# Will this change to a Trainium2 kernel pass its check?

The kernel runs 3 model parts in a row (siglip, confl, internlm) on the 8 cores of one Trainium2 chip. It is written with Tile and Bass and kept as a source tree under src/, which a build step joins into one file. The check builds it, runs it in the instruction-level simulator with the race detector on, and compares the outputs with a reference. The source before the change passes.

## The change

~~~diff
--- a/src/common/attn.py
+++ b/src/common/attn.py
@@ -15,9 +15,10 @@
         if i >= 2:
             nc.tensor.wait_ge(pp, i - 1)
         nc.tensor.matmul(A.f32(i % 2, 512), lhsT=q[h][:, t * 128 : (t + 1) * 128], rhs=k[h], start=True, stop=True).then_inc(ss, 1)
-    def exponent(i):
+    def maximum(i):
         nc.vector.wait_ge(ss, i + 1)
         nc.vector.tensor_reduce(nm[:, i : i + 1], A.f32(i % 2, 512), axis=AX.X, op=OP.max, negate=True).then_inc(mx, 1)
+    def exponent(i):
         nc.scalar.wait_ge(mx, i + 1)
         if i >= 3:
             nc.scalar.wait_ge(tt, i - 2)
@@ -71,8 +72,9 @@
         **tensors["fill"],
     }
     with e.tc.tile_critical(done=done):
-        score(0)
-        score(1)
+        for i in range(2):
+            score(i)
+            maximum(i)
         exponent(0)
         for i in range(8):
             fill(i)
@@ -80,6 +82,7 @@
                 exponent(i + 1)
             if i + 2 < 8:
                 score(i + 2)
+                maximum(i + 2)
             turn(i)
             if i >= 1 and (i - 1) % 4 == 3:
                 empty(i - 1)
--- a/src/confl/attn.py
+++ b/src/confl/attn.py
@@ -20,14 +20,13 @@
     nc.gpsimd.memset(s.v[:, :, :, DH : DH + 1], 1.0)
     nc.gpsimd.memset(s.PT[:, :, :, 0:PAD], 1.0)
     nc.gpsimd.memset(s.PT[:, :, :, 512 + PAD :], 1.0)
-    q = [s.qk[h * DH : (h + 1) * DH, 0, :] for h in range(2)]
-    k = [s.qk[h * DH : (h + 1) * DH, 1, :] for h in range(2)]
+    q, k = [s.q0[:], s.q1[:]], [s.k[:], s.k[:]]
     fill = Fill(e)
     def send(h, n):
         return [(0, WW, s.mixs[0:WW, 4 * n : 4 * n + 4, h * DH : (h + 1) * DH])]
     windows = [(4 + w // 4, w % 4, 4, 64 * w, WW) for w in range(8)]
     tensors = {
-        "qk": [s.qk], "small": s.small, "send": [s.mixs],
+        "qk": [s.q0, s.q1, s.k], "small": s.small, "send": [s.mixs],
         "fill": {(fill.pe, 1): aps(s.vT, e.c.ident_b) + banks(e, 5), (fill.sem, 1): aps(s.v) + banks(e, 5)},
     }
     attn.attention(e, "cf_attn", q, k, s.v, s.P, s.PT, s.small[:, 0:8], s.small[:, 16:32], send, DH, PAD, windows, fill, tensors)
--- a/src/confl/plan.py
+++ b/src/confl/plan.py
@@ -32,14 +32,16 @@
     "hall1": (ACT + 13312, [128, 8, 4 * W], BF),
     **{f"hid{m}": (ACT + 22528 + 1024 * m, [128, 512], BF) for m in range(4)},
     "rall": (ACT + 18432, [128, 8, W], F32),
-    "xm": (ACT + 50464 - 32, [128, K, W], BF),
+    "xm": (ACT + 50432, [128, K, W], BF),
     "cb": (ACT + 51456, [128, K, W], BF),
     **{f"send{i}": (ACT + 27648 + 3072 * i, [128, 8, 192 if i < 2 else 128], BF) for i in range(3)},
     **{f"recv{i}": (ACT + 36864 + 3072 * i, [128, 8, 192 if i < 2 else 128], BF) for i in range(3)},
     "hs": (ACT + 17408, [128, K, 14], F32),
     "halo": (ACT + 22528, [128, 10, K, 14], F32),
     "qraw": (ACT + 27648, [128, 2, 512], BF),
-    "qk": (ACT + 29696, [128, 2, 512], BF),
+    "k": (ACT + 29696, [128, 512], BF),
+    "q0": (ACT + 30720, [128, 512], BF),
+    "q1": (ACT + 48416, [128, 512], BF),
     "t1": (ACT + 31744, [128, 2, 512], BF),
     "t2": (ACT + 36864, [128, 2, 512], BF),
     "v": (ACT + 40960, [128, 4, 2, 65], BF),
--- a/src/confl/qkv.py
+++ b/src/confl/qkv.py
@@ -22,13 +22,15 @@
     for h, every in ((s.h0, s.hall0), (s.h1, s.hall1)):
         e.X.gather(every[:], h[:].rearrange("p k t -> p (k t)"))
     e.X.gather(s.rall[:], e.c.rs[:, 0:W])
+    e.nc.gpsimd.memset(s.q0[64:128, :], 0.0)
+    e.nc.gpsimd.memset(s.q1[0:64, :], 0.0)
 def qkv(e):
     nc, s, A = e.nc, e.cf, e.A
     pe, dv, ac = sems(e, "pe", "dv", "ac")
     order = ((1, "b_k", 1.0, s.qraw[:, 1, :]), (0, "b_q", SCALE, s.qraw[:, 0, :]), (2, "b_vln", 1.0, s.vT[:]))
     done = {
         (pe, 5): aps(s.wqkv, s.hall0, s.hall1, e.c.rotT, s.qraw) + banks(e, 3, 4, 5, 6, 7), (pe, 6): aps(e.c.ones_b) + banks(e, 2), (ac, 3): aps(s.qraw, s.vT, s.cols2) + banks(e, 3, 4, 5),
-        (dv, 9): aps(s.rall, s.qraw, s.t1, s.t2, s.cos, s.sin, s.qk) + banks(e, 3, 4, 5, 6, 7),
+        (dv, 6): aps(s.k), (dv, 9): aps(s.q0), (dv, 10): aps(s.rall, s.qraw, s.t1, s.t2, s.cos, s.sin, s.q1) + banks(e, 3, 4, 5, 6, 7),
     }
     with e.tc.tile_critical(done=done):
         for half, hall in enumerate((s.hall0, s.hall1)):
@@ -52,6 +54,7 @@
             nc.vector.wait_ge(pe, 4 + n)
             nc.vector.tensor_tensor(s.t2[:, i, :], A.f32(6 + n, 512), s.sin[:], OP.mult).then_inc(dv, 1)
             nc.vector.wait_ge(dv, 3 * n + 5)
-            nc.vector.tensor_tensor(s.qk[:, i, :], s.t1[:, i, :], s.t2[:, i, :], OP.add).then_inc(dv, 1)
+            for rows, out in ((slice(0, 64), s.q0), (slice(64, 128), s.q1)) if n else ((slice(0, 128), s.k),):
+                nc.vector.tensor_tensor(out[rows, :], s.t1[rows, i, :], s.t2[rows, i, :], OP.add).then_inc(dv, 1)
         busy(e, 2, 7).then_inc(pe, 1)
 
--- a/src/internlm/attn.py
+++ b/src/internlm/attn.py
@@ -10,7 +10,7 @@
     ps, turned = A.f32(5, 2, B), A.f32(6, 2, B)
     done = {
         (pe, 2): aps(*s.KT, s.qT, s.st, e.c.ident_f) + banks(e, 5, 6), (ac, 3): aps(s.pf, *s.stats) + banks(e, 6),
-        (dv, 12): aps(s.st, s.pf, s.pb, s.pdiag, e.c.ident_f, *s.stats) + banks(e, 5, 6),
+        (dv, 9): aps(s.pb), (dv, 12): aps(s.st, s.pf, s.pdiag, e.c.ident_f, *s.stats) + banks(e, 5, 6),
     }
     with e.tc.tile_critical(done=done):
         for b in range(B):
--- a/src/schedule.py
+++ b/src/schedule.py
@@ -42,6 +42,7 @@
     e.stream.after(e.cf.hall1)
     cf_load.weights_out(e)
     il_load.angles(e)
+    cache.load_keys(e, range(0, 4))
     cf_ffn.first(e)
     cf_load.diagonals(e, range(5, 8))
     keep_warm(e, 6, 8)
@@ -53,7 +54,6 @@
     cf_load.weights_pw1(e, 0)
     cf_load.weights_pw1(e, 1)
     cf_load.weights_pw2(e)
-    cache.load_keys(e, range(0, 8))
     cf_qkv.qkv(e)
     cf_attn.attention(e)
     cf_proj.window(e)
@@ -61,7 +61,7 @@
     cf_proj.project(e)
     e.stream.after(e.cf.mixr)
     cf_load.weights_ffn2(e)
-    cache.load_keys(e, range(8, 16))
+    cache.load_keys(e, range(4, 10))
     conv.gate(e)
     il_load.weights_qkv(e)
     cache.load_values(e, range(2, 3))
@@ -79,6 +79,8 @@
     cf_ffn.second(e)
     cache.turn_keys(e, range(7, 10))
     cf_ffn.total(e)
+    e.stream.after(e.cf.recv2)
+    cache.load_keys(e, range(10, 16))
     cf_out.output(e)
     cf_out.turned(e)
     cache.turn_keys(e, range(10, 16))
@@ -92,7 +94,7 @@
     cf_out.store(e)
     il_attn.scores(e)
     il_attn.mix(e)
-    keep_warm(e, 7, 10)
+    keep_warm(e, 7, 15)
     il_out.output(e)
 def run(e):
     siglip(e)
--- a/src/siglip/attn.py
+++ b/src/siglip/attn.py
@@ -33,8 +33,8 @@
 def attention(e):
     nc, s = e.nc, e.sg
     nc.gpsimd.memset(s.v[:, :, :, DH : DH + 1], 1.0)
-    q = [s.qk[0:DH, h, :] for h in range(2)]
-    k = [s.qk[0:DH, 2 + h, :] for h in range(2)]
+    q = [s.qk[:, h, :] for h in range(2)]
+    k = [s.qk[:, 2 + h, :] for h in range(2)]
     fill = Fill(e)
     def send(h, n):
         out = s.mixs[:].rearrange("p (t a) f -> p t a f", a=2)
--- a/src/siglip/load.py
+++ b/src/siglip/load.py
@@ -8,6 +8,7 @@
     full = [(i["siglip_" + n][:], 9, 128) for n in ("g_a", "b_a", "b_o", "g_m", "b_m", "b_down", "b_v")]
     up = i["siglip_b_up"]
     e.nc.gpsimd.memset(s.rows[:], 0.0)
+    e.nc.vector.memset(s.qk[:], 0.0)
     e.stream.rows(s.rows, [*full, (up[0:512], 4, 128), (up[512:538], 1, 26), (i["siglip_b_q"][:], 2, 72), (i["siglip_b_k"][:], 2, 72)], "act")
     runs = "(p j) f -> p j f"
     e.stream.load(s.wqkv, [(s.wqkv[:, :, j * 144 : (j + 1) * 144], i["siglip_w_" + n].rearrange(runs, j=K)) for j, n in enumerate("qkv")])
~~~

## Review

The diff replaces the conformer tensor qk by k, q0 and q1 in src/confl/plan.py and writes the offset of xm as 50432 instead of 50464 - 32, the same byte. Which tensors lie at the byte ranges of q0, q1, k and xm in this memory plan, and how large are they?

~~~text
$ cat -n src/confl/plan.py | sed -n '1,80p'
1	from src.common.arena import ACT, BF, CONST, F32, MID, W_A, W_B, W_C
2	from src.confl.config import K, W, WW
3	PLAN = {
4	    "rows": (MID + 8448, [128, 128], BF),
5	    "rows2": (W_C + 22528, [128, 128], BF),
6	    "rows3": (MID + 8704, [128, 128], BF),
7	    "cst": (MID + 8960, [128, 2, 4, 32], BF),
8	    "rep": (MID + 9472, [128, 2, 4, 128], BF),
9	    "cols": (CONST + 2432, [128, 128], F32),
10	    "cols2": (CONST + 2944, [128, 36], F32),
11	    "b16": (CONST + 5664, [128, 128], BF),
12	    "taps": (CONST + 3104, [128, 120], F32),
13	    "cos": (CONST + 3584, [128, 512], BF),
14	    "sin": (CONST + 4608, [128, 512], BF),
15	    "f1up": (W_B, [128, K, 512], BF),
16	    "f1down": (W_B + 8192, [128, 4, 1024], BF),
17	    "wqkv": (W_C, [128, K, 384], BF),
18	    "wo": (W_C + 6144, [128, K, 1024], BF),
19	    "pw1a": (W_A + 16384, [128, 4, 2048], BF),
20	    "pw1b": (W_A + 32768, [128, 4, 2048], BF),
21	    "pw2": (W_B, [128, K, 1024], BF),
22	    "f2up": (W_C, [128, K, 512], BF),
23	    "f2down": (W_C + 8192, [128, 4, 1024], BF),
24	    **{f"diag{k}": (MID + 3840 * k, [128, 15, 128], BF) for k in range(8)},
25	    "xf": (ACT, [128, K, W], F32),
26	    "xb": (ACT + 2048, [128, K, W], F32),
27	    "cen": (ACT + 4096, [128, K, WW], F32),
28	    "sq": (ACT + 6592, [128, K, WW], BF),
29	    "h0": (ACT + 7840, [128, 4, W], BF),
30	    "h1": (ACT + 8352, [128, 4, W], BF),
31	    "hall0": (ACT + 9216, [128, 8, 4 * W], BF),
32	    "hall1": (ACT + 13312, [128, 8, 4 * W], BF),
33	    **{f"hid{m}": (ACT + 22528 + 1024 * m, [128, 512], BF) for m in range(4)},
34	    "rall": (ACT + 18432, [128, 8, W], F32),
35	    "xm": (ACT + 50464 - 32, [128, K, W], BF),
36	    "cb": (ACT + 51456, [128, K, W], BF),
37	    **{f"send{i}": (ACT + 27648 + 3072 * i, [128, 8, 192 if i < 2 else 128], BF) for i in range(3)},
38	    **{f"recv{i}": (ACT + 36864 + 3072 * i, [128, 8, 192 if i < 2 else 128], BF) for i in range(3)},
39	    "hs": (ACT + 17408, [128, K, 14], F32),
40	    "halo": (ACT + 22528, [128, 10, K, 14], F32),
41	    "qraw": (ACT + 27648, [128, 2, 512], BF),
42	    "qk": (ACT + 29696, [128, 2, 512], BF),
43	    "t1": (ACT + 31744, [128, 2, 512], BF),
44	    "t2": (ACT + 36864, [128, 2, 512], BF),
45	    "v": (ACT + 40960, [128, 4, 2, 65], BF),
46	    "P": (ACT + 17856, [128, 3, 512], BF),
47	    "small": (ACT + 20928, [128, 64], F32),
48	    "PT": (ACT + 31744, [128, 2, 4, 526], BF),
49	    "mixs": (ACT + 42016, [78, 8, 128], BF),
50	    "vT": (ACT + 44064, [128, 512], BF),
51	    "mixr": (ACT + 45088, [78, 8, 128], BF),
52	    "mixT": (ACT + 21184, [128, K, WW], BF),
53	    "xw": (ACT + 31744, [128, K, WW], F32),
54	    "xa": (ACT + 34240, [128, K, WW], F32),
55	    "sig": (ACT + 36736, [128, K, WW], F32),
56	    "u": (ACT + 39232, [128, K, WW], BF),
57	    "cv": (ACT + 27648, [128, K, W], F32),
58	    "hn0": (ACT + 29696, [128, 4, W], BF),
59	    "hn1": (ACT + 30208, [128, 4, W], BF),
60	    "us": (ACT + 40480, [128, K, W], BF),
61	    "xaw": (ACT + 22528, [128, K, WW], BF),
62	    "cbw": (ACT + 23776, [128, K, WW], BF),
63	    "hw0": (ACT + 25024, [128, 4, WW], BF),
64	    "hw1": (ACT + 25664, [128, 4, WW], BF),
65	    "yT": (ACT + 25600, [128, K, W], BF),
66	    "yn": (ACT + 48416, [128, 512], BF),
67	    "zall": (MID, [128, 8, K * W], BF),
68	    "yall": (MID + 8192, [128, 8, 512], BF),
69	}
~~~

Line 35 of src/confl/plan.py shows xm at the same byte as in the diff (50464 - 32 = 50432), and line 66 shows yn at ACT + 48416, the offset that the diff gives q1. Line 37 puts send tiles over k and q0. From PLAN and the diff's names: where are the plans turned into tiles, and how are aliasing tiles ordered and released?

~~~text
$ grep -rnE 'PLAN|def aps|def banks|def sems|tile_critical|\.yn\b|class |tile_release|add_dep|alias|\bACT\b =|MID =|W_[ABC] =|CONST =|keep_warm' src
src/main.py:7:from src.confl.plan import PLAN as CF_PLAN
src/main.py:9:from src.internlm.plan import PLAN as IL_PLAN
src/main.py:12:from src.siglip.plan import PLAN as SG_PLAN
src/main.py:14:class Env:
src/main.py:23:    e.c, e.sg, e.cf = e.A.place_all(consts.PLAN), e.A.place_all(SG_PLAN, "sg_"), e.A.place_all(CF_PLAN, "cf_")
src/main.py:24:    e.il = e.A.place_all(IL_PLAN, "il_")
src/schedule.py:2:from src.common.order import keep_warm
src/schedule.py:9:    keep_warm(e, 5, 14)
src/schedule.py:21:    keep_warm(e, 6, 8)
src/schedule.py:31:    keep_warm(e, 7, 6)
src/schedule.py:36:    keep_warm(e, 6, 5)
src/schedule.py:41:    keep_warm(e, 7, 22)
src/schedule.py:47:    keep_warm(e, 6, 8)
src/schedule.py:51:    keep_warm(e, 7, 18)
src/schedule.py:73:    keep_warm(e, 5, 4)
src/schedule.py:95:    keep_warm(e, 7, 10)
src/internlm/attn.py:15:    with e.tc.tile_critical(done=done):
src/internlm/attn.py:56:    with e.tc.tile_critical(done=done):
src/internlm/plan.py:2:PLAN = {
src/internlm/cache.py:13:        with e.tc.tile_critical(done={(pe, 1): aps(e.c.ident_b) + banks(e, bank), (who, 1): [kt[:], *banks(e, bank)]}):
src/internlm/qkv.py:7:    with e.tc.tile_critical(done={(dv, 2 * n): aps(s.wqkv, s.cols, s.tmp, *[s.w[k] for k in blocks])}):
src/internlm/qkv.py:27:    with e.tc.tile_critical(done=done):
src/internlm/out.py:7:    with e.tc.tile_critical(done={(pe, 1): aps(s.mall, s.wo) + banks(e, 1)}):
src/common/proj.py:16:    with e.tc.tile_critical(done=done):
src/common/proj.py:50:    with e.tc.tile_critical(done=done):
src/common/norm.py:32:    with e.tc.tile_critical(done=done):
src/common/norm.py:79:    with e.tc.tile_critical(done=done):
src/common/arena.py:6:CONST = 0
src/common/arena.py:7:W_A = 6144
src/common/arena.py:8:W_B = 55872
src/common/arena.py:9:W_C = 72256
src/common/arena.py:11:MID = 129600
src/common/arena.py:12:ACT = 160320
src/common/arena.py:18:class Arena:
src/common/arena.py:34:class Placed:
src/common/stream.py:2:class Stream:
src/common/stream.py:11:        with self.e.tc.tile_critical(done={(sem, 16 * len(parts)): [tile[:]]}):
src/common/order.py:11:def sems(e, *names):
src/common/order.py:20:def keep_warm(e, bank, n):
src/common/order.py:22:    with e.tc.tile_critical(done={(pe, 1): [e.c.ones_b[:], *banks(e, bank)]}):
(68 lines in all)
~~~

The grep gave the places: src/common/arena.py places the plans and src/schedule.py orders the phases; the printed part of the 68 lines shows no use of yn. Which phases run between the moved load_keys calls, and what stands before the waits of stream.after in the schedule of the diff?

~~~text
$ cat -n src/schedule.py | sed -n '1,80p'
1	from src.common import consts
2	from src.common.order import keep_warm
3	from src.confl import attn as cf_attn, conv, ffn as cf_ffn, load as cf_load, out as cf_out, proj as cf_proj, qkv as cf_qkv
4	from src.internlm import attn as il_attn, cache, load as il_load, out as il_out, qkv as il_qkv
5	from src.siglip import attn as sg_attn, ffn as sg_ffn, load as sg_load, norm_in, proj as sg_proj, qkv as sg_qkv
6	def siglip(e):
7	    sg_load.first(e)
8	    e.pid_dve, e.pid_pool = e.nc.vector.partition_id(), e.nc.gpsimd.partition_id()
9	    keep_warm(e, 5, 14)
10	    norm_in.norm_in(e)
11	    sg_load.vectors(e)
12	    sg_load.weights(e)
13	    cf_load.rows(e)
14	    il_load.rows(e)
15	    consts.edges(e)
16	    cf_load.weights_ffn1(e)
17	    sg_qkv.qkv(e)
18	    sg_attn.attention(e)
19	    sg_proj.residual_in(e)
20	    sg_ffn.prepare(e)
21	    keep_warm(e, 6, 8)
22	    sg_proj.project(e)
23	    cf_load.vectors(e)
24	    il_load.vectors(e)
25	    cf_load.rotary(e)
26	    cf_ffn.prepare(e, "f1", e.cf.f1up, 6)
27	    e.stream.after(e.sg.hall1)
28	    cf_load.weights_qkv(e)
29	    cache.load_values(e, range(0, 2))
30	    cf_load.diagonals(e, range(0, 1))
31	    keep_warm(e, 7, 6)
32	    sg_ffn.up(e)
33	    cf_load.diagonals(e, range(1, 2))
34	    sg_ffn.down(e)
35	    cf_qkv.prepare(e)
36	    keep_warm(e, 6, 5)
37	    sg_ffn.total(e)
38	def confl(e):
39	    cf_ffn.norm_first(e)
40	    cf_load.diagonals(e, range(2, 5))
41	    keep_warm(e, 7, 22)
42	    e.stream.after(e.cf.hall1)
43	    cf_load.weights_out(e)
44	    il_load.angles(e)
45	    cf_ffn.first(e)
46	    cf_load.diagonals(e, range(5, 8))
47	    keep_warm(e, 6, 8)
48	    cf_ffn.total(e)
49	    cf_qkv.halo(e)
50	    cf_qkv.normed(e)
51	    keep_warm(e, 7, 18)
52	    e.stream.after(e.cf.hall1)
53	    cf_load.weights_pw1(e, 0)
54	    cf_load.weights_pw1(e, 1)
55	    cf_load.weights_pw2(e)
56	    cache.load_keys(e, range(0, 8))
57	    cf_qkv.qkv(e)
58	    cf_attn.attention(e)
59	    cf_proj.window(e)
60	    cache.turn_keys(e, range(0, 2))
61	    cf_proj.project(e)
62	    e.stream.after(e.cf.mixr)
63	    cf_load.weights_ffn2(e)
64	    cache.load_keys(e, range(8, 16))
65	    conv.gate(e)
66	    il_load.weights_qkv(e)
67	    cache.load_values(e, range(2, 3))
68	    cf_ffn.prepare(e, "f2", e.cf.f2up, 0)
69	    conv.taps(e)
70	    conv.finish(e)
71	    cf_ffn.norm_second(e)
72	    cache.turn_keys(e, range(2, 7))
73	    keep_warm(e, 5, 4)
74	    sg_ffn.turned(e)
75	    sg_ffn.gather(e)
76	    il_qkv.merge(e, range(0, 8))
77	    e.stream.after(e.cf.hall1)
78	    cache.load_values(e, range(3, 4))
79	    cf_ffn.second(e)
80	    cache.turn_keys(e, range(7, 10))
~~~

The schedule order was asked in the preceding look from the diff. The change to src/common/attn.py moves the tensor_reduce away from exponent. What do the score, maximum, exponent and turn steps wait on, which buffers and banks do they share, and what partitions do lhsT and rhs cover?

~~~text
$ cat -n src/common/attn.py | sed -n '1,80p'
1	from concourse import mybir
2	from src.common.order import aps, banks, sems
3	OP, AF, AX = mybir.AluOpType, mybir.ActivationFunctionType, mybir.AxisListType
4	def on_dve(i):
5	    return i + 1 - (i + 1) // 4
6	def attention(e, name, q, k, v, P, PT, nm, den, send, dh, pad, windows, fill, tensors):
7	    nc, A = e.nc, e.A
8	    ss, tt, mx, pp, ev, ea, pv, mo = sems(e, "ss", "tt", "mx", "pp", "ev", "ea", "pv", "mo")
9	    fl = fill.sem
10	    width = windows[0][4]
11	    groups = sorted({w[0] for w in windows})
12	    per = len(windows) // len(groups)
13	    def score(i):
14	        h, t = divmod(i, 4)
15	        if i >= 2:
16	            nc.tensor.wait_ge(pp, i - 1)
17	        nc.tensor.matmul(A.f32(i % 2, 512), lhsT=q[h][:, t * 128 : (t + 1) * 128], rhs=k[h], start=True, stop=True).then_inc(ss, 1)
18	    def exponent(i):
19	        nc.vector.wait_ge(ss, i + 1)
20	        nc.vector.tensor_reduce(nm[:, i : i + 1], A.f32(i % 2, 512), axis=AX.X, op=OP.max, negate=True).then_inc(mx, 1)
21	        nc.scalar.wait_ge(mx, i + 1)
22	        if i >= 3:
23	            nc.scalar.wait_ge(tt, i - 2)
24	        nc.scalar.activation(P[:, i % 3, :], A.f32(i % 2, 512), AF.Exp, bias=nm[:, i : i + 1]).then_inc(pp, 1)
25	    def turn(i):
26	        nc.tensor.wait_ge(pp, i + 1)
27	        if i >= 2:
28	            nc.tensor.wait_ge(ev, on_dve(i - 2))
29	            nc.tensor.wait_ge(ea, (i - 1) // 4)
30	        pt = A.bf(2 + i % 2, 4, 128)
31	        for kt in range(4):
32	            op = nc.tensor.transpose(pt[:, kt, :], P[:, i % 3, kt * 128 : (kt + 1) * 128], e.c.ident_b[:])
33	        op.then_inc(tt, 1)
34	    def empty(i):
35	        h, t = divmod(i, 4)
36	        dst, src = PT[:, h, :, pad + t * 128 : pad + (t + 1) * 128], A.bf(2 + i % 2, 4, 128)
37	        if i % 4 == 3:
38	            nc.scalar.wait_ge(tt, i + 1)
39	            nc.scalar.copy(dst, src).then_inc(ea, 1)
40	        else:
41	            nc.vector.wait_ge(tt, i + 1)
42	            nc.vector.tensor_copy(dst, src).then_inc(ev, 1)
43	    def mix(h):
44	        nc.tensor.wait_ge(ev, on_dve(4 * h + 3))
45	        nc.tensor.wait_ge(ea, h + 1)
46	        nc.tensor.wait_ge(fl, fill.v_ready)
47	        for n, (bank, part, parts, first, w) in enumerate(windows):
48	            ps = A.f32(bank + len(groups) * h, parts, dh + 1)[0:w, part, :]
49	            for kt in range(4):
50	                op = nc.tensor.matmul(ps, lhsT=PT[:, h, kt, first : first + w], rhs=v[:, kt, h, :], start=kt == 0, stop=kt == 3)
51	            if (n + 1) % per == 0:
52	                op.then_inc(pv, 1)
53	    def finish(h):
54	        for n, bank in enumerate(groups):
55	            g = len(groups) * h + n
56	            parts = windows[n * per][2]
57	            ps, d = A.f32(bank + len(groups) * h, parts, dh + 1)[0:width], den[0:width, g * per : (g + 1) * per]
58	            nc.vector.wait_ge(pv, g + 1)
59	            nc.vector.reciprocal(d, ps[:, :, dh]).then_inc(mo, 1)
60	            nc.vector.wait_ge(mo, 2 * g + 1)
61	            rows = send(h, n)
62	            for j, (lo, hi, out) in enumerate(rows):
63	                part = d[lo:hi].unsqueeze(2).to_broadcast([hi - lo, per, dh])
64	                op = nc.vector.tensor_tensor(out, ps[lo:hi, :, 0:dh], part, OP.mult)
65	            op.then_inc(mo, 1)
66	    done = {
67	        (pv, 2 * len(groups)): aps(PT, v) + banks(e, 4, 5, 6, 7),
68	        (ss, 8): aps(*tensors["qk"]) + banks(e, 0, 1), (tt, 8): aps(P, e.c.ident_b) + banks(e, 2, 3), (mx, 8): aps(tensors["small"]) + banks(e, 0, 1),
69	        (pp, 8): aps(P, tensors["small"]) + banks(e, 0, 1), (ev, 6): aps(PT) + banks(e, 2, 3), (ea, 2): aps(PT) + banks(e, 2, 3),
70	        (mo, 4 * len(groups)): aps(tensors["small"], *tensors["send"]) + banks(e, 4, 5, 6, 7),
71	        **tensors["fill"],
72	    }
73	    with e.tc.tile_critical(done=done):
74	        score(0)
75	        score(1)
76	        exponent(0)
77	        for i in range(8):
78	            fill(i)
79	            if i + 1 < 8:
80	                exponent(i + 1)
~~~

Line 17 now reads all 128 partitions of q and k, and src/schedule.py keeps sg_load.first ahead of norm_in and qkv. The diff zeroes the whole siglip qk in src/siglip/load.py. Which siglip tiles share the bytes of qk in the siglip plan, hence could overwrite the zeros?

~~~text
$ cat -n src/siglip/plan.py | sed -n '1,60p'
1	from src.common.arena import ACT, BF, CONST, F32, MID, W_A, W_B
2	from src.siglip.config import K, W
3	PLAN = {
4	    "rows": (MID + 8192, [128, 128], BF),
5	    "cols": (CONST + 1824, [128, 72], F32),
6	    "b16": (CONST + 5920, [128, 9], BF),
7	    "wqkv": (W_A, [128, K, 432], BF),
8	    "wo": (W_A + 7776, [128, K, 1152], BF),
9	    "wup": (W_A + 28512, [128, K, 538], BF),
10	    "wdown": (W_A + 38208, [128, 5, 1152], BF),
11	    **{f"xin{t}": (ACT + 2304 * t, [128, 1152], BF) for t in range(4)},
12	    "xn": (ACT + 9216, [128, 4, 1152], BF),
13	    "hT": (ACT + 18432, [128, K, 512], BF),
14	    "qk": (ACT + 27648, [128, 4, 512], BF),
15	    "v": (ACT + 31744, [128, 4, 2, 73], BF),
16	    "P": (ACT + 32928, [128, 3, 512], BF),
17	    "PT": (ACT + 36000, [128, 2, 4, 512], BF),
18	    "small": (ACT + 44192, [128, 80], F32),
19	    "mixs": (ACT + 44512, [64, 8, 144], BF),
20	    "mixr": (ACT + 46816, [64, 8, 144], BF),
21	    "xo": (ACT + 49120, [64, 1152], BF),
22	    "mixT": (ACT, [128, K, W], BF),
23	    "ga16": (ACT + 51424, [128, 2, K], BF),
24	    "ga": (ACT + 51488, [128, 2, K], F32),
25	    "x1": (ACT + 1152, [128, K, W], F32),
26	    "xb": (ACT + 3456, [128, K, W], F32),
27	    "rall": (ACT + 5760, [128, 8, W], F32),
28	    "sq": (ACT + 8064, [128, K, W], BF),
29	    "hall0": (ACT + 9216, [128, 8, 4 * W], BF),
30	    "hall1": (ACT + 13312, [128, 8, 5 * W], BF),
31	    "h0": (ACT + 18432, [128, 4, W], BF),
32	    "h1": (ACT + 18944, [128, 5, W], BF),
33	    **{f"hid{m}": (ACT + 19584 + 1024 * m, [128, 512], BF) for m in range(5)},
34	    "xm": (ACT + 24704, [128, K, W], BF),
35	    **{f"send{i}": (ACT + 27648 + 3072 * i, [128, 8, 192], BF) for i in range(3)},
36	    **{f"recv{i}": (ACT + 36864 + 3072 * i, [128, 8, 192], BF) for i in range(3)},
37	    "yT": (ACT + 47264, [128, K, W], BF),
38	    "yn": (W_B, [128, 576], BF),
39	    "yall": (MID + 16384, [128, 8, 576], BF),
40	}
~~~

The siglip plan was asked for in the look before this. For the moved loads of the diff and for the conformer q0, q1, k: who uses qk, qraw, yn, yT, recv and mixr tiles and the stream waits, and in which order of lines do memsets fall?

~~~text
$ grep -rnE '\.qk\b|"qk"|"yn"|s\.yn|load_keys|turn_keys|memset|stream\.after|recv2|recv\{|"K[0-9T]|"kn|hall1, |\.q0|\.xf\b' src
src/main.py:25:    arrivals = [getattr(s, n) for s in (e.sg, e.cf) for n in ("mixr", "hall0", "hall1", "rall", "recv0", "recv1", "recv2", "yall")] + [e.cf.halo, e.cf.zall, e.il.mall, e.il.yall]
src/main.py:26:    e.il.KT, e.il.V = [getattr(e.il, f"KT{c}") for c in range(16)], [getattr(e.il, f"V{c}") for c in range(4)]
src/schedule.py:27:    e.stream.after(e.sg.hall1)
src/schedule.py:42:    e.stream.after(e.cf.hall1)
src/schedule.py:52:    e.stream.after(e.cf.hall1)
src/schedule.py:56:    cache.load_keys(e, range(0, 8))
src/schedule.py:60:    cache.turn_keys(e, range(0, 2))
src/schedule.py:62:    e.stream.after(e.cf.mixr)
src/schedule.py:64:    cache.load_keys(e, range(8, 16))
src/schedule.py:72:    cache.turn_keys(e, range(2, 7))
src/schedule.py:77:    e.stream.after(e.cf.hall1)
src/schedule.py:80:    cache.turn_keys(e, range(7, 10))
src/schedule.py:84:    cache.turn_keys(e, range(10, 16))
src/schedule.py:86:    e.stream.after(e.cf.zall)
src/internlm/plan.py:9:    **{f"KT{c}": (KT + 2048 * c, [128, 8, 128], BF) for c in range(16)},
src/internlm/cache.py:3:def load_keys(e, chunks):
src/internlm/cache.py:7:def turn_keys(e, chunks):
src/common/attn.py:68:        (ss, 8): aps(*tensors["qk"]) + banks(e, 0, 1), (tt, 8): aps(P, e.c.ident_b) + banks(e, 2, 3), (mx, 8): aps(tensors["small"]) + banks(e, 0, 1),
src/common/consts.py:19:    nc.gpsimd.memset(c.mhalf[:], -0.5)
src/common/consts.py:20:    nc.gpsimd.memset(c.ones_f[:], 1.0)
src/common/consts.py:25:    nc.gpsimd.memset(c.ones_b[:], 1.0)
src/common/consts.py:26:    nc.gpsimd.memset(c.eps[:, 0:1], 1e-6)
src/common/consts.py:27:    nc.gpsimd.memset(c.eps[:, 1:2], 1e-5)
src/common/consts.py:28:    nc.gpsimd.memset(c.scrap[:], 1.0)
src/confl/proj.py:10:    nc.gpsimd.tensor_tensor(s.xw[:, :, PAD : PAD + W], s.xf[:], norm.spread(bo, W), OP.add)
src/confl/attn.py:20:    nc.gpsimd.memset(s.v[:, :, :, DH : DH + 1], 1.0)
src/confl/attn.py:21:    nc.gpsimd.memset(s.PT[:, :, :, 0:PAD], 1.0)
src/confl/attn.py:22:    nc.gpsimd.memset(s.PT[:, :, :, 512 + PAD :], 1.0)
src/confl/attn.py:23:    q = [s.qk[h * DH : (h + 1) * DH, 0, :] for h in range(2)]
src/confl/attn.py:24:    k = [s.qk[h * DH : (h + 1) * DH, 1, :] for h in range(2)]
src/confl/attn.py:30:        "qk": [s.qk], "small": s.small, "send": [s.mixs],
src/confl/plan.py:38:    **{f"recv{i}": (ACT + 36864 + 3072 * i, [128, 8, 192 if i < 2 else 128], BF) for i in range(3)},
src/confl/plan.py:42:    "qk": (ACT + 29696, [128, 2, 512], BF),
src/confl/plan.py:66:    "yn": (ACT + 48416, [128, 512], BF),
src/confl/conv.py:64:    used = {"src": [s.us], "x": [s.xb], "cols": [], "out": [s.xf], "copy": [s.xm]}
src/confl/conv.py:65:    proj.project(e, K, W, s.pw2, s.xb, s.xf, s.xm, [2, 3], used, src=s.us)
src/confl/ffn.py:25:    f.down(e, hid, FF, down, [s.send0, s.send1, s.send2], [s.recv0, s.recv1, s.recv2])
src/confl/ffn.py:28:    f.total(e, [s.recv0, s.recv1, s.recv2], 0.5, s.xb, [s.xm, s.xf], [s.xb])
src/confl/ffn.py:36:    normed(e, "f2", s.xf[:], s.xm, [s.xf, s.xm], hold=True)
src/confl/load.py:10:    e.nc.gpsimd.memset(s.rows2[:], 0.0)
(66 lines in all)
~~~

The list of users was asked for just before. The diff moves cache.load_keys in src/schedule.py, and src/internlm/cache.py holds a tile_critical for its turns. Which tiles do load_keys and turn_keys use, on which queue, and how many buffers are there?

~~~text
$ cat -n src/internlm/cache.py | sed -n '1,60p'
1	from src.common.order import aps, banks, sems
2	CHUNKS, RUN = 16, 8
3	def load_keys(e, chunks):
4	    past = e.ins["internlm_k_past"].rearrange("b o s e -> (b o s) e")
5	    for c in chunks:
6	        e.stream.whole((e.il.KT[c], past[c * 1024 : c * 1024 + 1024, :].rearrange("(p j) e -> p j e", j=RUN)))
7	def turn_keys(e, chunks):
8	    nc, A = e.nc, e.A
9	    pe, dv, ac = sems(e, "pe", "dv", "ac")
10	    for c in chunks:
11	        kt, bank = e.il.KT[c], 6 + c % 2
12	        who = ac if c % 2 else dv
13	        with e.tc.tile_critical(done={(pe, 1): aps(e.c.ident_b) + banks(e, bank), (who, 1): [kt[:], *banks(e, bank)]}):
14	            ps = A.bf(bank, 8, 128)
15	            for j in range(RUN):
16	                op = nc.tensor.transpose(ps[:, j, :], kt[:, j, :], e.c.ident_b[:])
17	            op.then_inc(pe, 1)
18	            dst = kt[:].rearrange("p b (j a) -> p j b a", j=RUN)
19	            src = ps.rearrange("p j (b a) -> p j b a", b=8)
20	            if c % 2:
21	                nc.scalar.wait_ge(pe, 1)
22	                nc.scalar.copy(dst, src).then_inc(ac, 1)
23	            else:
24	                nc.vector.wait_ge(pe, 1)
25	                nc.vector.tensor_copy(dst, src).then_inc(dv, 1)
26	def load_values(e, chunks):
27	    past = e.ins["internlm_v_past"].rearrange("b o s e -> s (b o) e")
28	    e.stream.whole(*[(e.il.V[c], past[:, c * 32 : c * 32 + 32, :]) for c in chunks])
~~~

The cache code was asked for just before. The il plan gives the places of the cache tiles named in the diff's load_keys. Which bytes do they take, and which of the ranges belong to other live tiles when the loads move earlier?

~~~text
$ cat -n src/internlm/plan.py | sed -n '1,60p'
1	from src.common.arena import ACT, BF, CONST, F32, KT, MID, W_A, W_B, W_C
2	PLAN = {
3	    "rows": (MID + 11520, [128, 128], BF),
4	    "cols": (CONST + 5952, [128, 16], F32),
5	    "cos": (CONST + 1824, [128, 64], BF),
6	    "sin": (CONST + 1952, [128, 64], BF),
7	    "wqkv": (W_A + 32768, [128, 16, 512], BF),
8	    "wo": (W_C + 16384, [128, 16, 256], BF),
9	    **{f"KT{c}": (KT + 2048 * c, [128, 8, 128], BF) for c in range(16)},
10	    **{f"V{c}": (W_A + 8192 * c, [128, 32, 128], BF) for c in range(4)},
11	    "z": (ACT, [128, 8, 128], BF),
12	    "sq": (ACT + 2048, [128, 8, 128], BF),
13	    "small": (ACT + 4096, [128, 128], F32),
14	    "qr": (ACT + 8704, [128, 3, 128], F32),
15	    "t1": (ACT + 10240, [128, 3, 128], F32),
16	    "t2": (ACT + 11776, [128, 3, 128], F32),
17	    "vb": (ACT + 13824, [128, 128], BF),
18	    "qT": (ACT + 14080, [128, 2, 128], BF),
19	    "st": (ACT + 14592, [128, 2, 128], F32),
20	    "pf": (ACT + 15616, [128, 2, 128], F32),
21	    "pb": (ACT + 16640, [128, 2, 128], BF),
22	    "PT": (ACT + 17152, [128, 2, 128], BF),
23	    "pdiag": (ACT + 17664, [128, 2, 128], BF),
24	    "mixT": (ACT + 18176, [128, 256], BF),
25	    "mall": (ACT + 18688, [128, 8, 256], BF),
26	    "xres": (ACT + 22784, [128, 1024], BF),
27	    "y2": (ACT + 24832, [128, 256], BF),
28	    "yall": (W_B + 4096, [128, 8, 256], BF),
29	    **{f"w{k}": (W_B + 8192 + 1024 * k, [128, 512], BF) for k in range(8)},
30	    "tmp": (MID + 25600, [128, 2, 512], F32),
31	}
~~~

Siglip qk (ACT + 27648, 4096 bytes) ends where v starts and meets no xin, xn or hT bytes. Line 9 of src/internlm/plan.py places the KT chunks, and line 6 of src/internlm/cache.py loads them by stream.whole; no shared bytes appeared there. Open: the diff splits pb at dv 9. Which access to pb in src/internlm/attn.py is last, and on which count?

~~~text
$ cat -n src/internlm/attn.py | sed -n '1,78p'
1	from concourse import mybir
2	from src.common.order import aps, banks, sems
3	from src.internlm.cache import RUN
4	from src.internlm.config import B, SCALE
5	OP, AF, AX = mybir.AluOpType, mybir.ActivationFunctionType, mybir.AxisListType
6	def scores(e):
7	    nc, s, A = e.nc, e.il, e.A
8	    pe, dv, ac = sems(e, "pe", "dv", "ac")
9	    new, mx, nm, total, d = (s.small[:, a : a + 2] for a in (8, 10, 12, 14, 16))
10	    ps, turned = A.f32(5, 2, B), A.f32(6, 2, B)
11	    done = {
12	        (pe, 2): aps(*s.KT, s.qT, s.st, e.c.ident_f) + banks(e, 5, 6), (ac, 3): aps(s.pf, *s.stats) + banks(e, 6),
13	        (dv, 12): aps(s.st, s.pf, s.pb, s.pdiag, e.c.ident_f, *s.stats) + banks(e, 5, 6),
14	    }
15	    with e.tc.tile_critical(done=done):
16	        for b in range(B):
17	            op = nc.tensor.matmul(ps[:, :, b], lhsT=s.KT[b // 8][:, b % 8, :], rhs=s.qT[:, :, b], start=True, stop=True)
18	        op.then_inc(pe, 1)
19	        nc.vector.wait_ge(pe, 1)
20	        nc.vector.tensor_copy(s.st[:], ps).then_inc(dv, 1)
21	        nc.tensor.wait_ge(dv, 1)
22	        for g in range(2):
23	            op = nc.tensor.transpose(turned[:, g, :], s.st[:, g, :], e.c.ident_f[:])
24	        op.then_inc(pe, 1)
25	        nc.vector.wait_ge(pe, 2)
26	        nc.vector.tensor_reduce(mx, turned, axis=AX.X, op=OP.max).then_inc(dv, 1)
27	        nc.vector.wait_ge(dv, 2)
28	        nc.vector.tensor_tensor(mx, mx, new, OP.max).then_inc(dv, 1)
29	        nc.vector.wait_ge(dv, 3)
30	        nc.vector.tensor_scalar(nm, mx, -SCALE, None, op0=OP.mult).then_inc(dv, 1)
31	        nc.vector.tensor_tensor(d, new, mx, OP.subtract).then_inc(dv, 1)
32	        nc.scalar.wait_ge(dv, 4)
33	        for g in range(2):
34	            nc.scalar.activation(s.pf[:, g, :], turned[:, g, :], AF.Exp, bias=nm[:, g : g + 1], scale=SCALE, accum_out=total[:, g : g + 1]).then_inc(ac, 1)
35	        nc.scalar.wait_ge(dv, 5)
36	        nc.scalar.activation(d, d, AF.Exp, scale=SCALE).then_inc(ac, 1)
37	        nc.vector.wait_ge(ac, 3)
38	        nc.vector.tensor_tensor(total, total, d, OP.add).then_inc(dv, 1)
39	        nc.vector.wait_ge(dv, 6)
40	        nc.vector.reciprocal(total, total).then_inc(dv, 1)
41	        nc.vector.wait_ge(dv, 7)
42	        for g in range(2):
43	            dst, src = s.pb[:, g, :].rearrange("p (a j) -> p a j", j=RUN), s.pf[:, g, :].rearrange("p (j a) -> p a j", j=RUN)
44	            nc.vector.tensor_scalar(dst, src, total[:, g : g + 1], None, op0=OP.mult).then_inc(dv, 1)
45	        nc.vector.tensor_tensor(d, d, total, OP.mult).then_inc(dv, 1)
46	        nc.vector.wait_ge(dv, 10)
47	        for g in range(2):
48	            nc.vector.tensor_scalar(s.pdiag[:, g, :], e.c.ident_f[:], d[:, g : g + 1], None, op0=OP.mult).then_inc(dv, 1)
49	def mix(e):
50	    nc, s, A = e.nc, e.il, e.A
51	    pe, dv, ac = sems(e, "pe", "dv", "ac")
52	    pt, ps = A.bf(7, 2, B), A.f32(0, 2, B)
53	    done = {
54	        (pe, 2): aps(s.pb, s.vb, s.pdiag, s.PT, *s.V, e.c.ident_b) + banks(e, 0, 7), (dv, 1): aps(s.PT) + banks(e, 7), (ac, 1): aps(s.mixT) + banks(e, 0),
55	    }
56	    with e.tc.tile_critical(done=done):
57	        for g in range(2):
58	            op = nc.tensor.transpose(pt[:, g, :], s.pb[:, g, :], e.c.ident_b[:])
59	        op.then_inc(pe, 1)
60	        nc.tensor.matmul(ps, lhsT=s.vb[:], rhs=s.pdiag[:], start=True, stop=True)
61	        nc.vector.wait_ge(pe, 1)
62	        nc.vector.tensor_copy(s.PT[:], pt).then_inc(dv, 1)
63	        nc.tensor.wait_ge(dv, 1)
64	        for b in range(B):
65	            op = nc.tensor.matmul(ps[:, :, b], lhsT=s.V[b // 32][:, b % 32, :], rhs=s.PT[:, :, b], start=False, stop=True, skip_group_check=True)
66	        op.then_inc(pe, 1)
67	        nc.scalar.wait_ge(pe, 2)
68	        nc.scalar.copy(s.mixT[:], ps.rearrange("p g b -> p (g b)")).then_inc(ac, 1)
69	    e.X.gather(s.mall[:], s.mixT[:])
~~~

The last write of pb is the second tensor_scalar of line 44, and the increments of lines 20, 26, 28, 30, 31, 38, 40 are seven, so pb ends at dv 9 and pdiag at 12; that split holds. In src/confl/qkv.py, which dv counts do the k, q0 and q1 writes reach, and where do the memsets stand?

~~~text
$ cat -n src/confl/qkv.py | sed -n '1,60p'
1	from concourse import mybir
2	from src.common import fold, norm
3	from src.common.order import aps, banks, busy, sems
4	from src.confl.config import COL, COL2, K, PAD, SCALE, W
5	from src.confl.ffn import vec
6	OP, AF = mybir.AluOpType, mybir.ActivationFunctionType
7	def halo(e):
8	    nc, s = e.nc, e.cf
9	    nc.gpsimd.tensor_copy(s.hs[:, :, 0:PAD], s.xf[:, :, 0:PAD])
10	    nc.gpsimd.tensor_copy(s.hs[:, :, PAD : 2 * PAD], s.xf[:, :, W - PAD : W])
11	    nc.gpsimd.memset(s.halo[:, 0, :, :], 0.0)
12	    nc.gpsimd.memset(s.halo[:, 9, :, :], 0.0)
13	    e.X.gather(s.halo[:, 1:9, :, :].rearrange("p r k t -> p r (k t)"), s.hs[:].rearrange("p k t -> p (k t)"))
14	def prepare(e):
15	    s, c = e.cf, COL["b_a"]
16	    q, k, v = (s.cols2[:, COL2[n] : COL2[n] + 1] for n in ("b_q", "b_k", "b_vln"))
17	    spans = [(0, 128, q, SCALE, q), (128, 128, k, 1.0, k), (256, 128, v, 1.0, None)]
18	    fold.fold(e, s.wqkv, K, spans, vec(s, "g_a"), s.b16[:, c : c + 8], 5, {"b16": s.b16, "cols": [s.cols, s.cols2]})
19	def normed(e):
20	    s = e.cf
21	    norm.center(e, s.xf, s.xm, K, W, 1, [s.h0, s.h1], s.sq[:, :, 0:W], [1, 2], {"x": [s.xf, s.xm], "sq": s.sq}, AF.Exp, 5)
22	    for h, every in ((s.h0, s.hall0), (s.h1, s.hall1)):
23	        e.X.gather(every[:], h[:].rearrange("p k t -> p (k t)"))
24	    e.X.gather(s.rall[:], e.c.rs[:, 0:W])
25	def qkv(e):
26	    nc, s, A = e.nc, e.cf, e.A
27	    pe, dv, ac = sems(e, "pe", "dv", "ac")
28	    order = ((1, "b_k", 1.0, s.qraw[:, 1, :]), (0, "b_q", SCALE, s.qraw[:, 0, :]), (2, "b_vln", 1.0, s.vT[:]))
29	    done = {
30	        (pe, 5): aps(s.wqkv, s.hall0, s.hall1, e.c.rotT, s.qraw) + banks(e, 3, 4, 5, 6, 7), (pe, 6): aps(e.c.ones_b) + banks(e, 2), (ac, 3): aps(s.qraw, s.vT, s.cols2) + banks(e, 3, 4, 5),
31	        (dv, 9): aps(s.rall, s.qraw, s.t1, s.t2, s.cos, s.sin, s.qk) + banks(e, 3, 4, 5, 6, 7),
32	    }
33	    with e.tc.tile_critical(done=done):
34	        for half, hall in enumerate((s.hall0, s.hall1)):
35	            for n, (i, _, _, _) in enumerate(order):
36	                for k in range(4):
37	                    lhsT = s.wqkv[:, 4 * half + k, i * 128 : (i + 1) * 128]
38	                    op = nc.tensor.matmul(A.f32(3 + n, 8, 64), lhsT=lhsT, rhs=hall[:, :, k * 64 : (k + 1) * 64], start=half + k == 0, stop=half * k == 3)
39	                if half:
40	                    op.then_inc(pe, 1)
41	        for n, (i, b, scale, out) in enumerate(order):
42	            nc.vector.wait_ge(pe, n + 1)
43	            nc.vector.tensor_tensor(A.f32(3 + n, 8, 64), A.f32(3 + n, 8, 64), s.rall[:], OP.mult).then_inc(dv, 1)
44	            nc.scalar.wait_ge(dv, n + 1)
45	            nc.scalar.activation(out, A.f32(3 + n, 512), AF.Identity, bias=s.cols2[:, COL2[b] : COL2[b] + 1], scale=scale).then_inc(ac, 1)
46	        for n in range(2):
47	            i = 1 - n
48	            nc.tensor.wait_ge(ac, n + 1)
49	            nc.tensor.matmul(A.f32(6 + n, 512), lhsT=e.c.rotT[:], rhs=s.qraw[:, i, :], start=True, stop=True).then_inc(pe, 1)
50	            nc.vector.wait_ge(ac, n + 1)
51	            nc.vector.tensor_tensor(s.t1[:, i, :], s.qraw[:, i, :], s.cos[:], OP.mult).then_inc(dv, 1)
52	            nc.vector.wait_ge(pe, 4 + n)
53	            nc.vector.tensor_tensor(s.t2[:, i, :], A.f32(6 + n, 512), s.sin[:], OP.mult).then_inc(dv, 1)
54	            nc.vector.wait_ge(dv, 3 * n + 5)
55	            nc.vector.tensor_tensor(s.qk[:, i, :], s.t1[:, i, :], s.t2[:, i, :], OP.add).then_inc(dv, 1)
56	        busy(e, 2, 7).then_inc(pe, 1)
~~~

Line 55 counts work: 3 (line 43), then 4, 5 and k at 6, then 7, 8, q0 at 9, q1 at 10, each as declared; i = 1 is k at n = 0. Open: the new memset of q0 meets the bytes of send1 (ACT + 30720), and stream.after gains recv2. How do after, whole, gather and the arrivals list of src/main.py order tiles?

~~~text
$ grep -rnE 'arrivals|def (after|whole|gather|send|place|place_all|__init__|exchange|scatter|load|rows)\b|dma_start|self\.X|e\.X =|\.tile\(|remote|self\.(sem|q|last|gate)|order_after|send_sem|\bdone=done|def total|def turned' src
src/main.py:25:    arrivals = [getattr(s, n) for s in (e.sg, e.cf) for n in ("mixr", "hall0", "hall1", "rall", "recv0", "recv1", "recv2", "yall")] + [e.cf.halo, e.cf.zall, e.il.mall, e.il.yall]
src/main.py:34:        with tc.collective(replica_groups=[list(range(8))], shared_outs=[t[:] for t in arrivals], sems=30) as cc:
src/main.py:35:            e.X = Exchange(cc)
src/internlm/attn.py:15:    with e.tc.tile_critical(done=done):
src/internlm/attn.py:56:    with e.tc.tile_critical(done=done):
src/internlm/load.py:3:def rows(e):
src/internlm/qkv.py:17:            e.nc.sync.dma_start(out=s.xres[64 * r : 64 * r + 64, 512 * c : 512 * c + 512], in_=e.cf.yall[64 * c : 64 * c + 64, 6 + r, :])
src/internlm/qkv.py:27:    with e.tc.tile_critical(done=done):
src/internlm/out.py:13:    nc.sync.dma_start(out=e.outs[2][:, :], in_=s.yall[:].rearrange("p r f -> p (r f)"))
src/common/proj.py:16:    with e.tc.tile_critical(done=done):
src/common/proj.py:50:    with e.tc.tile_critical(done=done):
src/common/proj.py:65:        e.nc.sync.dma_start(out=out[:, c * F : (c + 1) * F].rearrange("(r p) f -> p r f", p=64), in_=every[64 * c : 64 * c + 64, :, :])
src/common/norm.py:32:    with e.tc.tile_critical(done=done):
src/common/norm.py:79:    with e.tc.tile_critical(done=done):
src/common/arena.py:19:    def __init__(self, nc):
src/common/arena.py:23:    def place(self, name, shape, dtype, offset):
src/common/arena.py:28:    def place_all(self, plan, prefix=""):
src/common/arena.py:35:    def __init__(self, tensors):
src/common/stream.py:3:    def __init__(self, e):
src/common/stream.py:5:        self.queue = {"sp": e.nc.sync, "act": e.nc.scalar}
src/common/stream.py:8:    def load(self, tile, parts, queue="sp"):
src/common/stream.py:13:                self.queue[queue].dma_start(out=out, in_=src).then_inc(sem, 16)
src/common/stream.py:14:    def whole(self, *items):
src/common/stream.py:17:    def rows(self, rows, parts, queue="sp"):
src/common/stream.py:23:    def after(self, tile):
src/common/attn.py:73:    with e.tc.tile_critical(done=done):
src/common/fold.py:11:    with e.tc.tile_critical(done=done):
src/common/ffn.py:16:    with e.tc.tile_critical(done=done):
src/common/ffn.py:40:        with e.tc.tile_critical(done=done):
src/common/ffn.py:54:def total(e, recv, scale, xb, outs, used):
src/common/ffn.py:60:    with e.tc.tile_critical(done=done):
src/common/exchange.py:2:    def __init__(self, cc):
src/common/exchange.py:7:    def gather(self, every, mine, hold=False):
src/common/exchange.py:9:        inc = self.cc.remote_dma_broadcast_einops(every, mine, remote_sem=sem, repeat="R p f -> S p R f")
src/common/exchange.py:11:    def scatter(self, recv, send):
src/common/exchange.py:13:        inc = self.cc.remote_dma_broadcast_einops(
src/common/exchange.py:14:            recv.rearrange("p r f -> p (r f)"), send.rearrange("p s f -> p (s f)"), remote_sem=sem, rearrange="R p (S f) -> S p (R f)", sizes={"S": 8}
src/confl/attn.py:6:    def __init__(self, e):
src/confl/attn.py:8:        self.pe, self.sem = sems(e, "fp", "fe")
src/confl/attn.py:17:            nc.scalar.copy(s.v[:, :, :, 0:DH], ps).then_inc(self.sem, 1)
(64 lines in all)
~~~

The list gave the places: src/common/stream.py line 23 defines after, and src/common/exchange.py lines 7 and 11 the gathers and scatters; it did not show the ordering itself. The moved key loads all pass through stream.whole. What does after wait for, on which queue, and which semaphore counts does load declare?

~~~text
$ cat -n src/common/stream.py | sed -n '1,30p'
1	RINGS = {"sp": 16, "act": 12}
2	class Stream:
3	    def __init__(self, e):
4	        self.e = e
5	        self.queue = {"sp": e.nc.sync, "act": e.nc.scalar}
6	        self.ring = {q: [e.tc.alloc_semaphore(f"load_{q}{i}") for i in range(n)] for q, n in RINGS.items()}
7	        self.turn = dict.fromkeys(RINGS, 0)
8	    def load(self, tile, parts, queue="sp"):
9	        sem = self.ring[queue][self.turn[queue] % RINGS[queue]]
10	        self.turn[queue] += 1
11	        with self.e.tc.tile_critical(done={(sem, 16 * len(parts)): [tile[:]]}):
12	            for out, src in parts:
13	                self.queue[queue].dma_start(out=out, in_=src).then_inc(sem, 16)
14	    def whole(self, *items):
15	        for tile, src in items:
16	            self.load(tile, [(tile[:], src)])
17	    def rows(self, rows, parts, queue="sp"):
18	        at, items = 0, []
19	        for vec, n, w in parts:
20	            items.append((rows[at : at + n, 0:w], vec.rearrange("(a b) -> a b", b=w)))
21	            at += n
22	        self.load(rows, items, queue)
23	    def after(self, tile):
24	        sync = self.e.nc.sync
25	        sync.keepalive_nop([sync.lower_ap(tile[:])])
26	def blocks(ap):
27	    return ap.rearrange("(k p) f -> p k f", p=128)
~~~

stream.after is a keepalive_nop on nc.sync that names the tile; on the sp queue, load takes one of 16 semaphores in turn (12 on act) and declares 16 per part. How reuse of a ring semaphore is ordered was not read, nor how a scatter guards its source. Does the changed kernel pass with these two points open?

## Verdict

1. Score matmuls now read all 128 partitions. For conformer, the zeroed half of q0 or q1 cancels the other head in k. For siglip, memset zeroes qk before its use; in its plan xin, xn and hT end at or below ACT + 27648 and v starts at ACT + 31744.
2. k and q0 fill the old qk bytes; q1 ends at ACT + 49440, below xm (50432, unchanged). The conformer sharer is yn; siglip mixr and xo share it too, from an earlier phase. PT starts at 31744, where q0 ends.
3. src/confl/qkv.py lines 43 to 55 give k dv 6, q0 dv 9, q1 dv 10, as declared.
4. maximum(i) follows score(i) in program order. exponent(i) still waits for mx, and score(i + 2) for pp, so the bank is not overwritten early. The vector queue waits for a score whose own waits were issued earlier, so no cycle is seen.
5. pb is last written at dv 9 (src/internlm/attn.py line 44), pdiag at 12.
6. Keys 0 to 9 load ahead of their turns, and 10 to 15 after recv2 but ahead of turn_keys(10, 16).
7. Open: the q0 memset over send1 while a scatter may still read it, and ring semaphore reuse. Both rest on Tile's tracking, which was not read. They weigh most; likely they are ordered.

Forecast: passes.

## The check

~~~text
tile_stack_siglip_confl_internlm.py: 36 modules, 1533 lines
Relative error of output 0 in the simulator: 3.685e-03
Relative error of output 1 in the simulator: 5.426e-03
Relative error of output 2 in the simulator: 6.665e-03
1 passed
~~~

## What the pass rests on

The run answered the question: 1 passed, with errors of 3.685e-03, 5.426e-03 and 6.665e-03. The change puts the maximum of tile i + 2 on the vector queue directly after its score. Is the wait for pp in score what keeps the two PSUM banks A.f32(i % 2, 512) from being overwritten before the exponent has read them?

In score of src/common/attn.py, nc.tensor.wait_ge(pp, i - 1) holds score(i) until exponent(i - 2) has read bank i % 2. The exponent waits for mx before it raises pp, so the pp wait in score covers the maximum of that tile too; score itself has no wait for mx. Ahead of score(i) on that engine, turn(i - 3) waits for pp at i - 2, one short. Without the wait, score(2) writes bank 0 with nothing ordering it after exponent(0), and the race detector should report the matmul against the maximum or activation.

~~~diff
--- a/src/common/attn.py
+++ b/src/common/attn.py
@@ -12,8 +12,6 @@
     per = len(windows) // len(groups)
     def score(i):
         h, t = divmod(i, 4)
-        if i >= 2:
-            nc.tensor.wait_ge(pp, i - 1)
         nc.tensor.matmul(A.f32(i % 2, 512), lhsT=q[h][:, t * 128 : (t + 1) * 128], rhs=k[h], start=True, stop=True).then_inc(ss, 1)
     def maximum(i):
         nc.vector.wait_ge(ss, i + 1)
~~~

Data race: the race detector reports the score matmul's write to a PSUM bank against the tensor_reduce or the Exp activation that reads it, likely in the siglip attention, which runs first.

~~~text
tile_stack_siglip_confl_internlm.py: 36 modules, 1531 lines
E   concourse.bass_interp.WorkerRaceCondition: Worker process crashed during simulation: 1 (exit code 1), 2 (exit code 1), 3 (exit code 1), 4 (exit code 1), 5 (exit code 1), 6 (exit code 1), 7 (exit code 1), 8 (exit code 1)
E   Worker 1 raised bass_rust.PsumBankConflict: PSUM bank conflict (core 0): PE WRITE(bank0) and the earlier DVE READ(bank0) both use PSUM bank 0, partitions 0-31, and nothing orders them: the earlier instruction is DVE instruction #34 and engine PE is only synchronized with DVE instructions through #33. Two engines may not access one 2048-byte PSUM bank within the same 32-partition quadrant at the same time, reads included and whether or not their bytes overlap (here partitions 0-127 on DVE and 0-127 on PE): the bank is one single-ported RAM per partition and the hardware does not arbitrate. On trn2 the NEFF runs to completion and NRT reports TRAINIUM_NC_ERROR_TYPE_PSUM_COLLISION (NRT_EXEC_COMPLETED_WITH_ERR, code 1004), a colliding read can return corrupted data and a colliding Activation or DVE write is mostly dropped; measured for every pairing of a PE write, an Activation read or write and a DVE read or write in one block, clean across quadrants and across banks. Order the two with a semaphore wait, or put them on different banks. (neuron-cc's scheduler fences such pairs, in a p
E   Prior Instruction I-609 : DVE TensorReduce wait:S[pe]>=6 out=[dt.float32@timed_kernel/sg_small_121_set+60:[[80, 128], [1, 1]]] in=[dt.float32@bank0_set:[[512, 128], [1, 512]]] op=AluOpType.max axis=AxisListType.X negate=True  update:S[mx]++1 layer=timed_kernel
E   Current Instruction I-628 :  PE Matmult out=[dt.float32@bank0_set:[[512, 128], [1, 512]]] in=[dt.bfloat16@timed_kernel/sg_qk_117_set+1024:[[2048, 128], [1, 512]], dt.bfloat16@timed_kernel/sg_qk_117_set+256:[[2048, 128], [1, 128]]] start_tensor_calc=True stop_tensor_calc=True tile_size=(128, 128) tile_position=(0, 0)  update:S[ss]++1 layer=timed_kernel
E   Prior READ AP: PhysicalAccessPattern(ap=[[512, 128], [1, 512]], offset=0, dtype=dt.float32, dynamic_ap_info=None, memref='bank0', memsetref='bank0_set', shape_register=None, bass_ap=None)
E   Current WRITE AP: PhysicalAccessPattern(ap=[[512, 128], [1, 512]], offset=0, dtype=dt.float32, dynamic_ap_info=None, memref='bank0', memsetref='bank0_set', shape_register=None, bass_ap=None)
E   Prior Instruction Traceback:
E     File "test_sim_stack_siglip_confl_internlm.py", line 1161, in test_tile_stack_siglip_confl_internlm
E       _rtest()
E     File "test_sim_stack_siglip_confl_internlm.py", line 867, in test_tile_stack_siglip_confl_internlm
E       _ret = tile_stack_siglip_confl_internlm_kernel(tc, ins, outs)
E     File "src/main.py:36, in tile_stack_siglip_confl_internlm_kernel
E       schedule__run(e)
E     File "src/schedule.py:100, in schedule__run
E       schedule__siglip(e)
E     File "src/schedule.py:18, in schedule__siglip
E       siglip_attn__attention(e)
E     File "src/siglip/attn.py:47, in siglip_attn__attention
E       common_attn__attention(e, "sg_attn", q, k, s.v, s.P, s.PT, s.small[:, 60:68], s.small[:, 70:78], send, siglip_config__DH, 0, windows, fill, tensors)
E     File "src/common/attn.py:75, in common_attn__attention
E       maximum(i)
E     File "src/common/attn.py:18, in maximum
E       nc.vector.tensor_reduce(nm[:, i : i + 1], A.f32(i % 2, 512), axis=common_attn__AX.X, op=common_attn__OP.max, negate=True).then_inc(mx, 1)
E   Current Instruction Traceback:
E     File "test_sim_stack_siglip_confl_internlm.py", line 1161, in test_tile_stack_siglip_confl_internlm
E       _rtest()
E     File "test_sim_stack_siglip_confl_internlm.py", line 867, in test_tile_stack_siglip_confl_internlm
E       _ret = tile_stack_siglip_confl_internlm_kernel(tc, ins, outs)
E     File "src/main.py:36, in tile_stack_siglip_confl_internlm_kernel
E       schedule__run(e)
E     File "src/schedule.py:100, in schedule__run
E       schedule__siglip(e)
E     File "src/schedule.py:18, in schedule__siglip
E       siglip_attn__attention(e)
E     File "src/siglip/attn.py:47, in siglip_attn__attention
E       common_attn__attention(e, "sg_attn", q, k, s.v, s.P, s.PT, s.small[:, 60:68], s.small[:, 70:78], send, siglip_config__DH, 0, windows, fill, tensors)
E     File "src/common/attn.py:82, in common_attn__attention
E       score(i + 2)
E     File "src/common/attn.py:15, in score
E       nc.tensor.matmul(A.f32(i % 2, 512), lhsT=q[h][:, t * 128 : (t + 1) * 128], rhs=k[h], start=True, stop=True).then_inc(ss, 1)
E   (The other workers' errors are in this exception's `raised`, and on stderr.)
1 failed
~~~

## Why

The changed kernel passed with score(i) in src/common/attn.py, from i = 2 on, waiting on the tensor queue for pp at i - 1 before its matmul writes bank i % 2. exponent(i - 2) brings pp to that count after its own wait for mx, so the wait also covers maximum(i - 2). With the wait removed, the run failed in the siglip attention: worker 1 raised PsumBankConflict, a PE write to bank0 that nothing ordered after the DVE TensorReduce read. The runs do not isolate the zeroed rows, the split dv counts, the moved key loads or the memset of q0 over the bytes of send1. To carry away: the versions whose score waited for the exponent two tiles back passed, and the one without that wait failed on bank0.

Read before the verdict: src/confl/plan.py:1-80, src/schedule.py:1-80, src/common/attn.py:1-80, src/siglip/plan.py:1-60, src/internlm/cache.py:1-60, src/internlm/plan.py:1-60, src/internlm/attn.py:1-78, src/confl/qkv.py:1-60, src/common/stream.py:1-30.
